# Will this change to a Trainium2 kernel pass its check?

The kernel runs 3 model parts in a row (dcn, ernie, nllbd) on the 8 cores of one Trainium2 chip. It is written with Tile and Bass and kept as a source tree under src/, which a build step joins into one file. The check builds it, runs it in the instruction-level simulator with the race detector on, and compares the outputs with a reference. The source before the change passes.

## The change

~~~diff
--- a/src/common/exchange.py
+++ b/src/common/exchange.py
@@ -21,16 +21,16 @@
         self.sem = dict(zip(landings, cc.sems, strict=True))
         self.arrival: dict[str, float] = {}
         self.rings_free = 0.0
-        self.quiet, self.next_send = 0.0, 0.0
+        self.next_send = 0.0
         self.deferred: list = []
-    def fence(self, behind) -> None:
-        kit = self.kit
-        fence = kit.nc.gpsimd.memset(kit.sb("fence")[:], 0.0)
-        sync = mybir.DependencyInfo(mybir.DependencyClass.Sync, mybir.DependencyReason.DATA)
-        kit.tc.add_manual_dep(fence.ins, behind.ins.name, sync, reason="sends behind a landed exchange")
+    def _touch(self, name: str):
+        some = self.landings[name]
+        while len(some.shape) > 2:
+            some = some[:, 0]
+        return self.kit.nc.gpsimd.tensor_copy(out=self.kit.sb("fence")[:1, :1], in_=some[:1, :1])
     def send_deferred(self) -> None:
         kit, now = self.kit, self.kit.clock.now
-        while self.deferred and (kit.long_done or self.quiet <= now < self.next_send - AHEAD):
+        while self.deferred and (kit.long_done or now < self.next_send - AHEAD):
             name, src, form = self.deferred.pop(0)
             self._send(name, src, form)
     def _send(self, name: str, src, form: dict) -> None:
@@ -46,10 +46,14 @@
             self.send_deferred()
             return
         self._send(name, src, form)
-        if name in self.kit.expected:
-            self.arrival[name] = self.kit.clock.now + self.kit.expected[name]
-        self.quiet = self.arrival[name]
-        self.next_send = self.quiet + self.kit.windows.get(name, 0.0)
+        if name in self.kit.exchanges:
+            took, until = self.kit.exchanges[name]
+            self.arrival[name] = self.kit.clock.now + took
+            self.next_send = self.arrival[name] + until
+            self.kit.event(name, self._touch(name))
+            for send in self.kit.hooks.get(name, []):
+                send()
+            self.send_deferred()
     def gather(self, name: str, src, pattern: str, sizes=None, fill: bool = False) -> None:
         self._broadcast(name, src, fill, repeat=pattern, sizes=sizes)
     def scatter(self, name: str, src, pattern: str, sizes=None, fill: bool = False) -> None:
--- a/src/common/kit.py
+++ b/src/common/kit.py
@@ -16,10 +16,8 @@
         self.arena = Arena(sbuf, psum, slots, stages, SBUF_LIMIT)
         self.stream, self.pipeline = Stream(self, loads), Pipeline(self)
         self.sb, self.ring = self.arena.sb, self.arena.ring
-        self.windows: dict[str, float] = {}
-        self.expected: dict[str, float] = {}
+        self.exchanges: dict[str, tuple] = {}
         self.hooks: dict[str, list] = {}
-        self.landed: list = []
         self.log: list[tuple[str, float]] = []
         self.rank = self.tc.nc.sync.partition_id()
         self.parity = self.rank % 2
@@ -39,13 +37,4 @@
         return self.arena.slots[slot].born in self.entered
     def event(self, name: str, inst=None) -> None:
         self.stream.event(name, inst)
-        if name in self.hooks:
-            self.landed.append((name, inst))
-    def call_hooks(self) -> None:
-        while self.landed:
-            name, inst = self.landed.pop(0)
-            self.net.fence(inst)
-            for send in self.hooks[name]:
-                send()
-        self.net.send_deferred()
 
--- a/src/common/mm.py
+++ b/src/common/mm.py
@@ -9,14 +9,12 @@
     for i, (lhsT, rhs) in enumerate(pairs):
         done.append(nc.tensor.matmul(out, lhsT=lhsT, rhs=rhs, start=first and i == 0, stop=last and i == len(pairs) - 1))
     return done[0]
-def in_units(nc, out, pairs, columns: int, unit: float = 0.9, started=None):
+def in_units(nc, out, pairs, columns: int, unit: float = 0.9):
     pairs = list(pairs)
     step = max(1, round(unit / busy(1, columns)))
     for a in range(0, len(pairs), step):
         part = pairs[a : a + step]
-        first = accumulate(nc, out, part, a == 0, a + step >= len(pairs))
-        if started and a == 0:
-            started(first)
+        accumulate(nc, out, part, a == 0, a + step >= len(pairs))
         yield busy(len(part), columns), 0.0
 def turn(kit, ps, src, rows: int) -> None:
     kit.nc.tensor.transpose(out=ps, in_=src, identity=kit.sb("ident")[:rows, :rows])
@@ -33,9 +31,6 @@
     tokens = ps.shape[0]
     pairs = [(ones[:1, :tokens], row) for row in rows] + [(lhsT(k), weight(k)) for k in range(k_tiles)]
     return accumulate(nc, ps, pairs)
-def scale_rows(kit, weight, k_tiles, gain: str, multiply) -> None:
-    for k in k_tiles:
-        multiply(weight[:, k, :], weight[:, k, :], kit.vec.col(gain, k))
 def warm(kit, microseconds: float) -> None:
     some, n = kit.sb("warm"), 256
     count = int(microseconds / busy(1, n))
--- a/src/common/vectors.py
+++ b/src/common/vectors.py
@@ -47,6 +47,10 @@
         group = self.home[name]
         i = group.at[name] + k
         return self.kit.sb(group.name)[:, i : i + 1]
+    def cols(self, name: str, count: int, tokens: int):
+        group = self.home[name]
+        a = group.at[name]
+        return self.kit.sb(group.name)[:, a : a + count].unsqueeze(2).broadcast_to([P, count, tokens])
     def row(self, name: str, start: int, width: int):
         group = self.home[name]
         a = group.at[name] + start
--- a/src/ernie/enter.py
+++ b/src/ernie/enter.py
@@ -14,14 +14,22 @@
     nc.vector.tensor_tensor(out=ss[:, 0:1], in0=ss[:, 0:1], in1=ss[:, 1:2], op=ALU.add)
     nc.vector.tensor_scalar(out=ss[:, 0:1], in0=ss[:, 0:1], scalar1=1.0 / D, scalar2=EPS, op0=ALU.mult, op1=ALU.add)
     root(kit, ss[:, 0:1], P)
-    yield busy(8, P), 1.0
-    rstd = yield from spread(kit, ring, ss[:, 0:1], kit.sb("ernie.diag")[:], kit.sb("perm32")[:])
-    for part in range(PARTS):
-        cols = slice(part * SHARE, (part + 1) * SHARE)
-        over = rstd[:, cols].unsqueeze(1).broadcast_to([P, KD, SHARE])
-        nc.vector.tensor_tensor(out=kit.sb(f"ernie.hT.{'abc'[part]}")[:], in0=yT[:, :, cols], in1=over, op=ALU.mult)
-        if part == 0:
-            gather(kit, part)
+    gained = kit.sb("ernie.y0g")
+    for cols in (slice(0, SHARE), slice(SHARE, MINE)):
+        over = kit.vec.cols("ernie_g_a", KD, cols.stop - cols.start)
+        nc.vector.tensor_tensor(out=gained[:, :, cols], in0=yT[:, :, cols], in1=over, op=ALU.mult)
+        if cols.start == 0:
+            yield busy(8, P), 1.0
+            rstd = yield from spread(kit, ring, ss[:, 0:1], kit.sb("ernie.diag")[:], kit.sb("perm32")[:])
+            times_rstd(kit, rstd, 0)
+            gather(kit, 0)
+    for part in range(1, PARTS):
+        times_rstd(kit, rstd, part)
+    gather(kit, 1)
+def times_rstd(kit, rstd, part: int) -> None:
+    cols = slice(part * SHARE, (part + 1) * SHARE)
+    over = rstd[:, cols].unsqueeze(1).broadcast_to([P, KD, SHARE])
+    kit.nc.vector.tensor_tensor(out=kit.sb(f"ernie.hT.{'abc'[part]}")[:], in0=kit.sb("ernie.y0g")[:, :, cols], in1=over, op=ALU.mult)
 def gather(kit, part: int) -> None:
     name = "abc"[part]
     kit.net.gather(f"ernie.hT.all.{name}", kit.sb(f"ernie.hT.{name}")[:], "R p k t -> S p R k t", fill=part > 0)
--- a/src/ernie/leave.py
+++ b/src/ernie/leave.py
@@ -4,9 +4,8 @@
     at = lambda name: kit.sb(f"ernie.{name}.{c.name}")
     nc, part, yT, y = kit.nc, at("part.in"), at("yT"), at("y")
     ps = ring.next((P, KD, c.share), F32)
-    landed = lambda inst: kit.event(f"ernie.part.{c.name}", inst)
     pairs = [(kit.sb("ident")[:], part[:, r, :, :]) for r in range(CORES)]
-    yield from in_units(nc, ps[:], pairs, KD * c.share, started=landed)
+    yield from in_units(nc, ps[:], pairs, KD * c.share)
     nc.vector.tensor_tensor(out=yT[:], in0=ps[:], in1=at("x1T")[:], op=ALU.add)
     yield 0.0, 0.8
     back = ring.next((c.share, KD, P), BF16)
--- a/src/ernie/mlp.py
+++ b/src/ernie/mlp.py
@@ -17,9 +17,8 @@
     for m in range(KH):
         ps = ring.next((P, 2, n if 2 * n <= HALF else HALF), F32)[:, :, :n]
         for i, w in enumerate((wg, wu)):
-            landed = (lambda inst: kit.event(f"ernie.h2T.{c.name}", inst)) if m == i == 0 else None
             pairs = [(w[:, k, m * P : (m + 1) * P], every[:, :, k, :]) for k in range(KD)]
-            for unit in in_units(nc, ps[:, i, :], pairs, n, started=landed):
+            for unit in in_units(nc, ps[:, i, :], pairs, n):
                 yield unit
                 settle()
         pending.append((m, ps))
--- a/src/ernie/oproj.py
+++ b/src/ernie/oproj.py
@@ -2,24 +2,23 @@
 from src.common.mm import in_units
 from src.common.norms import end_mean_square, mean_square, spread
 from src.ernie.config import ALL_HEADS, EPS, HEADS
-def run(kit, ring, c, beside=lambda: None):
+def run(kit, ring, c):
     at = lambda name: kit.sb(f"ernie.{name}.{c.name}")
     nc, mix, x1T, h2T = kit.nc, at("mix.in"), at("x1T"), at("h2T")
     wo = [kit.sb(f"ernie.wo.{i}") for i in range(4)]
     ps = ring.next((P, KD, c.share), F32)
     for n in range(KD):
         pairs = [(wo[i // 4][:, i % 4, n * P : (n + 1) * P], mix[:, i // HEADS, i % HEADS, :]) for i in range(ALL_HEADS)]
-        landed = (lambda inst: kit.event(f"ernie.mix.{c.name}", inst)) if n == 0 else None
-        yield from in_units(nc, ps[:, n, :], pairs, max(c.share, 54), started=landed)
+        yield from in_units(nc, ps[:, n, :], pairs, c.share)
     nc.vector.tensor_tensor(out=x1T[:], in0=ps[:], in1=kit.sb("ernie.y0T")[:, :, c.mine], op=ALU.add)
-    beside()
-    yield 0.0, 1.2
+    yield 0.0, 0.9
     ps = ring.next((c.share, 1), F32)
     mean_square(kit, ps[:], x1T[:], at("sq")[:])
     end_mean_square(kit, at("ms")[:], ps[:], EPS)
-    beside()
-    yield 0.3, 1.2
+    gained = at("x1g")
+    nc.vector.tensor_tensor(out=gained[:], in0=x1T[:], in1=kit.vec.cols("ernie_g_m", KD, c.share), op=ALU.mult)
+    yield 0.2, 1.2
     rstd = yield from spread(kit, ring, at("ms")[:], at("diag")[:], kit.sb("ident32")[: c.share, : c.share])
-    nc.vector.tensor_tensor(out=h2T[:], in0=x1T[:], in1=rstd[:].unsqueeze(1).broadcast_to([P, KD, c.share]), op=ALU.mult)
+    nc.vector.tensor_tensor(out=h2T[:], in0=gained[:], in1=rstd[:].unsqueeze(1).broadcast_to([P, KD, c.share]), op=ALU.mult)
     kit.net.gather(f"ernie.h2T.all.{c.name}", h2T[:], "R p k t -> S p R k t", fill=c.fills)
 
--- a/src/ernie/plan.py
+++ b/src/ernie/plan.py
@@ -4,7 +4,7 @@
 from src.common.vectors import Group
 from src.ernie import rope
 from src.ernie.config import A, ALL_HEADS, BLOCKS, C, CHUNKS, HEADS, HIDDEN, MINE, PARTS, QUERIES, TOKENS
-GROUPS = [Group("ernie.cols", {"ernie_g_a": D, "ernie_g_m": D}, "dcn.in", "ernie.norm", "ernie.o.a")]
+GROUPS = [Group("ernie.cols", {"ernie_g_a": D, "ernie_g_m": D}, "dcn.in", "dcn.c2", "ernie.o.c")]
 KH = HIDDEN // P
 WIDE = SHARE * CORES
 def query_slots(q) -> list[Slot]:
@@ -28,6 +28,7 @@
     return [
         Slot(at("mix"), (P, CORES, HEADS, c.share), BF16, first_mix, at("o")),
         Slot(at("x1T"), (P, KD, c.share), F32, at("o"), at("out")),
+        Slot(at("x1g"), (P, KD, c.share), F32, at("o"), at("o")),
         Slot(at("sq"), (P, KD, c.share), BF16, at("o"), at("o")),
         Slot(at("ms"), (c.share, 1), F32, at("o"), at("o")),
         Slot(at("diag"), (c.share, c.share), F32, at("o"), at("o")),
@@ -67,6 +68,7 @@
         Slot("ernie.cosT", (P, TOKENS), BF16, "ernie.norm", qkv),
         Slot("ernie.sinT", (P, TOKENS), BF16, "ernie.norm", qkv),
         Slot("ernie.y0T", (P, KD, MINE), BF16, "ernie.norm", f"ernie.o.{C.name}"),
+        Slot("ernie.y0g", (P, KD, MINE), F32, "ernie.norm", "ernie.norm"),
         Slot("ernie.junk", (P, HALF), BF16, "dcn.c2", "dcn.c2", copies=2),
         Slot("ernie.ss", (P, 2), F32, "dcn.c2", "ernie.norm"),
         Slot("ernie.diag", (P, MINE), F32, "ernie.norm", "ernie.norm"),
--- a/src/ernie/qkv.py
+++ b/src/ernie/qkv.py
@@ -9,17 +9,17 @@
     def of_keys(k: int):
         tokens = every[:, :, k, :]
         return tokens.rearrange("p r (e u) -> p e r u", e=2) if q.part == 0 else tokens
-    def project(weight, rhs, n: int, started=None):
+    def project(weight, rhs, n: int):
         ps = ring.next((P, n), F32)
-        yield from in_units(nc, ps[:], [(weight[:, k, :], rhs(k)) for k in range(KD)], n, started=started)
+        yield from in_units(nc, ps[:], [(weight[:, k, :], rhs(k)) for k in range(KD)], n)
         return ps
     finish = None
-    heads = [(m, wq[:, :, m * P : (m + 1) * P], lambda k: every[:, :, k, q.start : q.start + q.share], q.cols, qT[:, m, q.cols], SCALE) for m in range(HEADS)]
-    keys = [(0, kit.sb("ernie.wk")[:], of_keys, all_cols, kT[:, all_cols], 1.0)]
-    landed = (lambda inst: kit.event(f"ernie.hT.{q.name}", inst)) if q.keys else None
-    for i, (_, weight, rhs, cols, out, scale) in enumerate(keys * q.keys + heads):
+    of_queries = lambda k: every[:, :, k, q.start : q.start + q.share]
+    heads = [(wq[:, :, m * P : (m + 1) * P], of_queries, q.cols, qT[:, m, q.cols], SCALE) for m in range(HEADS)]
+    keys = [(kit.sb("ernie.wk")[:], of_keys, all_cols, kT[:, all_cols], 1.0)]
+    for i, (weight, rhs, cols, out, scale) in enumerate(keys * q.keys + heads):
         n = cols.stop - cols.start
-        ps = yield from project(weight, rhs, n, landed if i == 0 else None)
+        ps = yield from project(weight, rhs, n)
         raw = kit.sb(f"ernie.raw.{q.name}", i)[:, :n]
         nc.scalar.activation(out=raw, in_=ps[:], func=ACT.Copy, scale=scale)
         if finish:
--- a/src/nllbd/enter.py
+++ b/src/nllbd/enter.py
@@ -1,8 +1,9 @@
 from src.common.norms import bn
 from src.nllbd.config import TOKENS
-def run(kit):
+def send(kit):
     kit.net.gather("nllbd.in", kit.sb("ernie.y.a")[:], "R q f -> S (R q) f")
-    first, *_ = [bn(kit, kit.sb("nllbd.in"), TOKENS, "nllbd", part, 2) for part in range(2)]
-    kit.event("nllbd.in", first)
     yield 0.0, 0.0
+def begin(kit) -> None:
+    for part in range(2):
+        bn(kit, kit.sb("nllbd.in"), TOKENS, "nllbd", part, 2)
 
--- a/src/nllbd/residual.py
+++ b/src/nllbd/residual.py
@@ -10,10 +10,8 @@
     for part in range(PARTS):
         a = part * n
         ps = banks[part % 2][:, part // 2 * n : (part // 2 + 1) * n]
-        first = token_major(kit, ps, lambda k: mix[:, k, :], KD, lambda k: weight[:, k, a : a + n], [kit.vec.row(f"nllbd_b_{name}", a, n)])
+        token_major(kit, ps, lambda k: mix[:, k, :], KD, lambda k: weight[:, k, a : a + n], [kit.vec.row(f"nllbd_b_{name}", a, n)])
         nc.vector.tensor_tensor(out=out[:, a : a + n], in0=ps, in1=x[:TOKENS, a : a + n], op=ALU.add)
         bn(kit, out, TOKENS, "nllbd", part, PARTS)
-        if a == 0:
-            kit.event("nllbd.mix.own" if name == "o" else "nllbd.mix.cross", first)
         yield busy(KD + 1, n), 0.0
 
--- a/src/plan.py
+++ b/src/plan.py
@@ -32,12 +32,12 @@
     return [
         *d["c0"], *d["cols"],
         *held("dcn.x", d["d1"][:1]), *d["d1"][1:], *d["d2"][:1], *d["c1"], *d["d2"][1:], *d["d3"], *d["rows"][:1], *d["c2"], *d["rows"][1:],
-        *e["cols"], *e["rope"], *n["vectors"][:1], *n["vectors"][2:], *e["heads"], *n["memory"], *e["out"][:2],
-        *held("ernie.hT.a", e["out"][2:]),
-        *held("ernie.mix.a", n["vectors"][1:2], e["up"], e["down"]),
-        *held("ernie.h2T.a", n["narrow"]),
-        *held("ernie.part.a", n["own"]),
-        *held("nllbd.in", n["cross"], n["mlp"][:1]),
+        *e["cols"], *e["rope"], *n["vectors"][:1], *n["vectors"][2:], *e["heads"], *n["memory"], *e["out"][:1],
+        *held("ernie.hT.all.a", e["out"][1:]),
+        *held("ernie.mix.in.a", n["vectors"][1:2], e["up"], e["down"]),
+        *held("ernie.h2T.all.a", n["narrow"]),
+        *held("ernie.part.in.a", n["own"][:0]),
+        *held("nllbd.in", n["own"], n["cross"], n["mlp"][:1]),
         *held("nllbd.mix.own", n["mlp"][1:]),
     ]
 
--- a/src/schedule.py
+++ b/src/schedule.py
@@ -2,7 +2,7 @@
 from src.common import consts, exchange, outputs
 from src.common.dims import D, SHARE
 from src.common.kit import Kit
-from src.common.mm import scale_rows, warm
+from src.common.mm import warm
 from src.common.vectors import Vectors
 from src.common.weave import Fill, weave
 from src.dcn import cross, deep, pairs, tail
@@ -16,7 +16,7 @@
 from src.nllbd import leave as nllbd_leave
 from src.nllbd import mlp as nllbd_mlp
 OUTPUTS = {"out0": (4, SHARE), "out1.a": (1, SHARE // 2), "out1.e": (1, SHARE // 2), "out1.b": (1, SHARE), "out1.c": (1, SHARE)}
-EXPECTED = {
+EXCHANGES = {
     "ernie.hT.all.a": (9.0, 10.0), "ernie.mix.in.a": (4.5, 7.5), "ernie.h2T.all.a": (5.0, 7.0), "ernie.part.in.a": (5.0, 3.5),
     "nllbd.in": (4.0, 14.0), "nllbd.mix.own": (4.0, 18.0), "nllbd.mix.cross": (4.0, 14.0), "nllbd.hid.all": (9.0, 3.0),
 }
@@ -29,8 +29,8 @@
         with exchange.opened(kit, landings) as kit.net:
             dcn(kit)
             kit.fill = Fill(kit.clock, filling_chain(kit), kit.net.send_deferred)
-            kit.expected, kit.windows = ({name: times[i] for name, times in EXPECTED.items()} for i in range(2))
-            weave(kit.clock, long_chain(kit), kit.fill, lambda us: warm(kit, us), kit.call_hooks, kit.end_long)
+            kit.exchanges = EXCHANGES
+            weave(kit.clock, long_chain(kit), kit.fill, lambda us: warm(kit, us), kit.net.send_deferred, kit.end_long)
             kit.enter("end.fill")
             kit.outputs["out1.c"].send()
             kit.outputs["out1.c"].own()
@@ -76,15 +76,15 @@
     tail.norm(kit)
     rope.double(kit)
     warm(kit, 3.0)
+    kit.vec.turn("ernie.cols", kit.ring(6, 1))
     tail.finish(kit, sums)
 def long_chain(kit):
     high, landed = kit.ring(6, 2), kit.net.landed
     kit.outputs = make_outputs(kit)
     y0, y1a = kit.outputs["out0"], kit.outputs["out1.a"]
     kit.hooks = {
-        "ernie.hT.a": [lambda: ernie_enter.gather(kit, 1)],
-        "ernie.mix.a": [lambda: ernie_enter.gather(kit, 2)],
-        "ernie.h2T.a": [lambda: y0.send(1)],
+        "ernie.mix.in.a": [lambda: ernie_enter.gather(kit, 2)],
+        "ernie.h2T.all.a": [lambda: y0.send(1)],
         "nllbd.in": [lambda: y0.send(1)],
         "nllbd.mix.own": [lambda: y0.send(2), lambda: y1a.send(1)],
     }
@@ -92,9 +92,6 @@
         kit.enter(name)
         yield from chain
     yield from stage("ernie.norm", ernie_enter.run(kit, kit.ring(0, 4)))
-    kit.vec.turn("ernie.cols", kit.ring(6, 1))
-    for name in ("wk", "wq", "wv"):
-        scale_rows(kit, kit.sb(f"ernie.{name}"), range(8), "ernie_g_a", kit.nc.scalar.mul)
     rope.tables(kit, kit.ring(2, 2))
     kit.vec.turn("nllbd.turned", kit.ring(7, 1))
     yield 2.0, 0.0
@@ -104,13 +101,7 @@
     yield from stage("ernie.attn.a", attention.attend(kit, "a", (0,), kit.ring(4, 2), kit.ring(6, 1), kit.ring(7, 1)))
     attention.send(kit, A)
     yield from landed("ernie.mix.in.a", 5.5)
-    to_scale = [(kit.sb(f"ernie.{name}"), k) for name in ("wg", "wu") for k in range(8)]
-    def scale_some(count: int = 4) -> None:
-        for _ in range(min(count, len(to_scale))):
-            weight, k = to_scale.pop(0)
-            scale_rows(kit, weight, [k], "ernie_g_m", kit.nc.vector.tensor_scalar_mul)
-    yield from stage("ernie.o.a", oproj.run(kit, high, A, beside=scale_some))
-    scale_some(16)
+    yield from stage("ernie.o.a", oproj.run(kit, high, A))
     yield from landed("ernie.h2T.all.a", 6.0)
     kit.vec.turn("nllbd.norms", high)
     yield from stage("ernie.up.a", mlp.up(kit, high, A))
@@ -118,8 +109,9 @@
     y0.own()
     yield from landed("ernie.part.in.a", 8.0)
     yield from stage("ernie.out.a", ernie_leave.run(kit, high, A))
-    yield from stage("nllbd.in", nllbd_enter.run(kit))
+    yield from stage("nllbd.in", nllbd_enter.send(kit))
     yield from landed("nllbd.in", 6.0)
+    nllbd_enter.begin(kit)
     yield 0.0, 1.5
     yield from narrow.norm(kit, high, kit.sb("nllbd.in"), "a", parts=2)
     yield from stage("nllbd.qkv", narrow.qkv(kit, high))
~~~

## Review

The diff rewrites the send logic in src/common/exchange.py, replacing the memset fence and its manual dependency with a tensor_copy of the landed tile. Which lines set up landings, semaphores, waits and the fence slot, and how does _send order a remote write?

~~~text
$ cat -n src/common/exchange.py | sed -n '1,80p'
1	from contextlib import contextmanager
2	from concourse import mybir
3	from concourse.libnrt import get_dma_mask_from_physical
4	from concourse.replica_groups import PhysicalAddress, logical_to_physical_core_id
5	from src.common.dims import CORES, GROUPS
6	POOL = mybir.EngineType.Pool
7	FIXED, RATE = 3.0, 0.15e6
8	AHEAD = 2.0
9	ALL_ENGINES = 16
10	def address(arm, rank: int):
11	    logical = arm.logical - arm.logical % CORES + rank
12	    return PhysicalAddress.from_phys(logical_to_physical_core_id(logical, arm.node_id_4), node_id=arm.node_id_4)
13	def target(arm, rank: int) -> dict:
14	    pa = address(arm, rank)
15	    return {"pid": pa.pnc, "routing_id": pa.rid, "dma_engine_mask": get_dma_mask_from_physical(arm.pa.phys, pa.phys)}
16	def incoming(arm, rank: int) -> int:
17	    return get_dma_mask_from_physical(address(arm, rank).phys, arm.pa.phys).bit_count()
18	class Exchange:
19	    def __init__(self, kit, cc, landings: dict):
20	        self.kit, self.cc, self.landings = kit, cc, landings
21	        self.sem = dict(zip(landings, cc.sems, strict=True))
22	        self.arrival: dict[str, float] = {}
23	        self.rings_free = 0.0
24	        self.quiet, self.next_send = 0.0, 0.0
25	        self.deferred: list = []
26	    def fence(self, behind) -> None:
27	        kit = self.kit
28	        fence = kit.nc.gpsimd.memset(kit.sb("fence")[:], 0.0)
29	        sync = mybir.DependencyInfo(mybir.DependencyClass.Sync, mybir.DependencyReason.DATA)
30	        kit.tc.add_manual_dep(fence.ins, behind.ins.name, sync, reason="sends behind a landed exchange")
31	    def send_deferred(self) -> None:
32	        kit, now = self.kit, self.kit.clock.now
33	        while self.deferred and (kit.long_done or self.quiet <= now < self.next_send - AHEAD):
34	            name, src, form = self.deferred.pop(0)
35	            self._send(name, src, form)
36	    def _send(self, name: str, src, form: dict) -> None:
37	        out, sem = self.landings[name], self.sem[name]
38	        inc = self.cc.remote_dma_broadcast_einops(out, src, remote_sem=sem, **form)
39	        self.cc.wait_inc(sem, inc, acquire=[out])
40	        start = max(self.kit.clock.now, self.rings_free)
41	        self.rings_free = start + out.nbytes() / RATE
42	        self.arrival[name] = self.rings_free + FIXED
43	    def _broadcast(self, name: str, src, fill: bool, **form) -> None:
44	        if fill:
45	            self.deferred.append((name, src, form))
46	            self.send_deferred()
47	            return
48	        self._send(name, src, form)
49	        if name in self.kit.expected:
50	            self.arrival[name] = self.kit.clock.now + self.kit.expected[name]
51	        self.quiet = self.arrival[name]
52	        self.next_send = self.quiet + self.kit.windows.get(name, 0.0)
53	    def gather(self, name: str, src, pattern: str, sizes=None, fill: bool = False) -> None:
54	        self._broadcast(name, src, fill, repeat=pattern, sizes=sizes)
55	    def scatter(self, name: str, src, pattern: str, sizes=None, fill: bool = False) -> None:
56	        self._broadcast(name, src, fill, rearrange=pattern, sizes=sizes)
57	    def landed(self, name: str, share: float = 0.0):
58	        while name not in self.arrival:
59	            self.send_deferred()
60	            assert name in self.arrival or not self.kit.long_done, f"{name} is never sent"
61	            if name not in self.arrival:
62	                yield 0.0, 1.0, 0.0
63	        yield from self.kit.clock.until(self.arrival[name], share)
64	    def swap_pairs(self, name: str, pieces: list) -> None:
65	        out, sem = self.landings[name], self.sem[name]
66	        for arm in self.kit.tc.SwitchCoreId([POOL]):
67	            for piece, src in pieces:
68	                self.cc.remote_dma(piece(out), src, remote_sem=sem, **target(arm, arm.logical % CORES ^ 1))
69	        self.cc.wait_inc(sem, ALL_ENGINES * len(pieces), acquire=[out])
70	    def to_first(self, name: str, piece, src) -> None:
71	        sem = self.sem[name]
72	        for arm in self.kit.tc.SwitchCoreId([POOL]):
73	            rank = arm.logical % CORES
74	            if rank:
75	                self.cc.remote_dma(piece(rank), src, remote_sem=sem, **target(arm, 0))
76	        self.rings_free = max(self.kit.clock.now, self.rings_free) + (CORES - 1) * src.nbytes() / RATE
77	    def end_first(self, name: str, pieces: int) -> None:
78	        out, sem = self.landings[name], self.sem[name]
79	        for arm in self.kit.tc.SwitchCoreId([POOL]):
80	            if arm.logical % CORES == 0:
~~~

Lines 36-39 of src/common/exchange.py show _send following its broadcast with a wait that acquires the landing, and lines 26-30 the memset fence ordered by a manual dependency; the fence slot's shape was not shown. The vectors hunk adds cols, and the plan and schedule hunks move turn of ernie.cols. What does turn read, write and allocate, and when must its group be loaded?

~~~text
$ cat -n src/common/vectors.py | sed -n '1,62p'
1	from dataclasses import dataclass
2	from src.common.arena import Slot
3	from src.common.dims import BF16, F32, P
4	from src.common.stream import Load
5	@dataclass(frozen=True)
6	class Group:
7	    name: str
8	    vectors: dict
9	    born: str
10	    turned: str
11	    dies: str
12	    @property
13	    def unit(self) -> int:
14	        return P if self.turned else 1
15	    @property
16	    def at(self) -> dict[str, int]:
17	        places, place = {}, 0
18	        for name, length in self.vectors.items():
19	            places[name] = place
20	            place += length // self.unit
21	        return places
22	    @property
23	    def size(self) -> int:
24	        return sum(self.vectors.values()) // self.unit
25	    def slots(self) -> list[Slot]:
26	        if not self.turned:
27	            return [Slot(self.name, (1, self.size), BF16, self.born, self.dies)]
28	        raw = Slot(f"{self.name}.raw", (self.size, P), BF16, self.born, self.turned)
29	        return [raw, Slot(self.name, (P, self.size), F32, self.turned, self.dies)]
30	    def load(self) -> Load:
31	        def part(name: str):
32	            a, n = self.at[name], self.vectors[name] // self.unit
33	            if self.turned:
34	                return lambda tile: tile[a : a + n, :], lambda kit: kit.ins[name].rearrange("(k p) -> k p", p=P)
35	            return lambda tile: tile[:, a : a + n], lambda kit: kit.ins[name].unsqueeze(0)
36	        return Load(f"{self.name}.raw" if self.turned else self.name, tuple(part(name) for name in self.vectors))
37	class Vectors:
38	    def __init__(self, kit, groups: list[Group]):
39	        self.kit, self.groups = kit, {g.name: g for g in groups}
40	        self.home = {name: g for g in groups for name in g.vectors}
41	    def turn(self, group: str, ring) -> None:
42	        kit, n = self.kit, self.groups[group].size
43	        ps = ring.next((P, n), BF16)
44	        kit.nc.tensor.transpose(out=ps[:], in_=kit.sb(f"{group}.raw")[:], identity=kit.sb("ident")[:n, :n])
45	        kit.nc.vector.tensor_copy(out=kit.sb(group)[:], in_=ps[:])
46	    def col(self, name: str, k: int):
47	        group = self.home[name]
48	        i = group.at[name] + k
49	        return self.kit.sb(group.name)[:, i : i + 1]
50	    def row(self, name: str, start: int, width: int):
51	        group = self.home[name]
52	        a = group.at[name] + start
53	        return self.kit.sb(group.name)[:, a : a + width]
~~~

Lines 41-45 of src/common/vectors.py show turn taking one bank from a ring, transposing the raw tile on the tensor engine and copying on the vector engine; lines 28-29 show the gain tile born at the turned stage, now dcn.c2. How does src/common/arena.py, imported at line 2 there, place slots and banks between those stages?

~~~text
$ cat -n src/common/arena.py | sed -n '1,80p'
1	from dataclasses import dataclass
2	from src.common.dims import BANK, BANKS, P, size_of
3	ALIGN = 32
4	MARGINS = ((16.0, 20.0), (12.0, 15.0), (8.0, 15.0), (5.0, 12.0), (1.0, 10.0))
5	@dataclass(frozen=True)
6	class Stage:
7	    name: str
8	    start: float
9	    end: float
10	    fills: bool = False
11	@dataclass(frozen=True)
12	class Slot:
13	    name: str
14	    shape: tuple
15	    dtype: object
16	    born: str
17	    dies: str
18	    copies: int = 1
19	    @property
20	    def stride(self) -> int:
21	        n = size_of(self.dtype)
22	        for d in self.shape[1:]:
23	            n *= d
24	        return -(-n // ALIGN) * ALIGN
25	    @property
26	    def nbytes(self) -> int:
27	        return self.stride * self.copies
28	def place(slots: list[Slot], stages: list[Stage], margins=MARGINS[-1]) -> tuple[dict[str, int], int]:
29	    near, far = margins
30	    at = {s.name: (i, s) for i, s in enumerate(stages)}
31	    life = {}
32	    for s in slots:
33	        (a, born), (b, dies) = at[s.born], at[s.dies]
34	        assert s.name not in life and born.start <= dies.end, s.name
35	        life[s.name] = (a, born, b, dies)
36	    def before(x, y) -> bool:
37	        (_, _, end, dies), (start, born, _, _) = x, y
38	        if dies.fills == born.fills:
39	            return end < start and dies.end + near <= born.start
40	        return dies.end + far <= born.start
41	    def apart(x, y) -> bool:
42	        return before(x, y) or before(y, x)
43	    done: list[tuple[int, int, tuple]] = []
44	    offsets = {}
45	    for slot in sorted(slots, key=lambda s: (-s.nbytes, life[s.name][0], life[s.name][2])):
46	        mine = life[slot.name]
47	        busy = sorted((lo, hi) for lo, hi, other in done if not apart(mine, other))
48	        start = 0
49	        for lo, hi in busy:
50	            if start + slot.nbytes <= lo:
51	                break
52	            start = max(start, hi)
53	        offsets[slot.name] = start
54	        done.append((start, start + slot.nbytes, mine))
55	    return offsets, max(hi for _, hi, _ in done)
56	class Ring:
57	    def __init__(self, arena: "Arena", first: int, count: int):
58	        assert first + count <= BANKS
59	        self.arena, self.first, self.count, self.turn = arena, first, count, 0
60	    def next(self, shape, dtype, name: str = "ps"):
61	        nbytes = size_of(dtype)
62	        for d in shape[1:]:
63	            nbytes *= d
64	        wide = -(-nbytes // BANK)
65	        if self.turn % self.count + wide > self.count:
66	            self.turn = 0
67	        bank = self.first + self.turn % self.count
68	        self.turn = (self.turn + wide) % self.count
69	        return self.arena.bank(bank, shape, dtype, name)
70	class Arena:
71	    def __init__(self, sbuf, psum, slots: list[Slot], stages: list[Stage], limit: int):
72	        self.sbuf, self.psum = sbuf, psum
73	        self.slots = {s.name: s for s in slots}
74	        for margins in MARGINS:
75	            self.offsets, self.total = place(slots, stages, margins)
76	            if self.total <= limit:
77	                break
78	        assert self.total <= limit, f"the plan takes {self.total} bytes of a partition, {limit} are there"
79	        self.tiles: dict[tuple[str, int], object] = {}
80	    def sb(self, name: str, copy: int = 0):
~~~

Lines 36-40 of src/common/arena.py compare two tiles by the planned times of their stages with a margin, and by stage order too where both or neither of the stages fill; lines 65-69 give banks by the ring's position and the tile's width. The moved turn of ernie.cols in src/schedule.py uses bank 6. Which stage is entered there, and which dcn rings cover bank 6 while sums is still pending for tail.finish?

~~~text
$ cat -n src/schedule.py | sed -n '24,103p'
24	    with tc.sbuf_pool(name="sbuf", bufs=1) as sbuf, tc.psum_pool(name="psum", bufs=1) as psum, tc.manual_schedule():
25	        kit = Kit(tc, ins, outs, sbuf, psum, plan.STAGES, plan.slots(), plan.loads())
26	        kit.vec = Vectors(kit, plan.GROUPS)
27	        landings = {name: kit.sb(name)[:] for name in plan.LANDINGS}
28	        landings |= {name: outputs.landing(kit, name, *sizes) for name, sizes in OUTPUTS.items()}
29	        with exchange.opened(kit, landings) as kit.net:
30	            dcn(kit)
31	            kit.fill = Fill(kit.clock, filling_chain(kit), kit.net.send_deferred)
32	            kit.expected, kit.windows = ({name: times[i] for name, times in EXPECTED.items()} for i in range(2))
33	            weave(kit.clock, long_chain(kit), kit.fill, lambda us: warm(kit, us), kit.call_hooks, kit.end_long)
34	            kit.enter("end.fill")
35	            kit.outputs["out1.c"].send()
36	            kit.outputs["out1.c"].own()
37	            nllbd_leave.finish(kit)
38	            kit.outputs["out1.c"].finish(fence=True)
39	        kit.enter("end")
40	        print("LOG", kit.clock.now, [(n, round(t, 1)) for n, t in kit.log])
41	def make_outputs(kit) -> dict:
42	    y0, ya, yb, yc = (kit.sb(name) for name in ("dcn.y", "ernie.y.a", "ernie.y.b", "ernie.y.c"))
43	    half, out = SHARE // 2, lambda name, *args, **more: outputs.Output(kit, name, *args, **more)
44	    every = [
45	        out("out0", y0[:], 0, 0, blocks=4, pieces=4),
46	        out("out1.a", ya[:], 1, 0, part=(1, 2)),
47	        out("out1.e", yb[:half, :], 1, 0, part=(0, 2)),
48	        out("out1.b", yb[half:, :], 1, 1),
49	        out("out1.c", yc[:], 1, 2),
50	    ]
51	    return {o.name: o for o in every}
52	def dcn(kit) -> None:
53	    consts.make(kit)
54	    dcn_enter.load(kit)
55	    kit.enter("dcn.in")
56	    warm(kit, 5.0)
57	    turns = kit.ring(2, 4)
58	    dcn_enter.turned(kit, turns, 0)
59	    kit.enter("dcn.c0")
60	    tiles = cross.start(kit, kit.ring(0, 2))
61	    dcn_enter.turned(kit, turns, 1)
62	    dcn_enter.own_channels(kit)
63	    kit.vec.turn("dcn.cols", kit.ring(6, 1))
64	    cross.run(kit, 0, tiles)
65	    kit.enter("dcn.d1")
66	    deep.first(kit, kit.ring(2, 4))
67	    kit.enter("dcn.d2")
68	    sums = deep.start_second(kit, kit.ring(2, 2))
69	    kit.enter("dcn.c1")
70	    cross.run(kit, 1, pairs.banks(kit.ring(0, 2), 4))
71	    deep.second(kit, sums)
72	    kit.enter("dcn.d3")
73	    sums = deep.last(kit, kit.ring(4, 4))
74	    kit.enter("dcn.c2")
75	    tail.cross(kit, kit.ring(0, 4))
76	    tail.norm(kit)
77	    rope.double(kit)
78	    warm(kit, 3.0)
79	    tail.finish(kit, sums)
80	def long_chain(kit):
81	    high, landed = kit.ring(6, 2), kit.net.landed
82	    kit.outputs = make_outputs(kit)
83	    y0, y1a = kit.outputs["out0"], kit.outputs["out1.a"]
84	    kit.hooks = {
85	        "ernie.hT.a": [lambda: ernie_enter.gather(kit, 1)],
86	        "ernie.mix.a": [lambda: ernie_enter.gather(kit, 2)],
87	        "ernie.h2T.a": [lambda: y0.send(1)],
88	        "nllbd.in": [lambda: y0.send(1)],
89	        "nllbd.mix.own": [lambda: y0.send(2), lambda: y1a.send(1)],
90	    }
91	    def stage(name: str, chain):
92	        kit.enter(name)
93	        yield from chain
94	    yield from stage("ernie.norm", ernie_enter.run(kit, kit.ring(0, 4)))
95	    kit.vec.turn("ernie.cols", kit.ring(6, 1))
96	    for name in ("wk", "wq", "wv"):
97	        scale_rows(kit, kit.sb(f"ernie.{name}"), range(8), "ernie_g_a", kit.nc.scalar.mul)
98	    rope.tables(kit, kit.ring(2, 2))
99	    kit.vec.turn("nllbd.turned", kit.ring(7, 1))
100	    yield 2.0, 0.0
101	    yield from stage("nllbd.mem", memory.turned(kit, kit.ring(0, 4)))
102	    yield from landed("ernie.hT.all.a")
103	    yield from stage("ernie.qkv.a", qkv.run(kit, kit.ring(4, 4), QUERIES["a"]))
~~~

Line 73 of src/schedule.py gives deep.last banks 4 to 7, and its sums pass to tail.finish at line 79; the hunk puts the turn in bank 6 just before that, at stage dcn.c2. Which banks does sums hold after deep.last in src/dcn/deep.py?

~~~text
$ cat -n src/dcn/deep.py | sed -n '1,56p'
1	from src.common.dims import ACT, F32, HALF, KD, P
2	from src.common.mm import accumulate
3	from src.dcn.config import WHO
4	from src.dcn.pairs import banks, begin, crossed, fills
5	from src.dcn.plan import KH, KO
6	def _relu(kit, name: str, tiles: list, filling, out, bias: str, sources: list) -> None:
7	    def empty(i: int):
8	        for j in range(2):
9	            n = 2 * i + j
10	            last = kit.nc.scalar.activation(out=out[:, :, n, :], in_=tiles[i][:, j], func=ACT.Relu, bias=kit.vec.col(bias, n), scale=1.0)
11	        return last
12	    kit.pipeline.run(name, kit.nc.scalar, filling, empty, [*sources, out, kit.sb("dcn.cols"), *tiles])
13	def first(kit, ring) -> None:
14	    xT, out = kit.sb("dcn.xT"), kit.sb("dcn.h1T")
15	    weights = [kit.sb(f"dcn.d1.{half}") for half in range(2)]
16	    tiles = banks(ring, KH)
17	    def filling():
18	        for i, tile in enumerate(tiles):
19	            w, n0 = weights[i // 2], 2 * (i % 2)
20	            terms = [(lambda n, k=k: w[:, k, (n0 + n) * P : (n0 + n + 1) * P], xT[:, :, k, :]) for k in range(KD)]
21	            yield from fills(kit, [tile], terms)
22	    _relu(kit, "dcn_d1", tiles, filling(), out, "dcn_b_d1", [xT, *weights])
23	    kit.net.swap_pairs("dcn.h1T.other", crossed(out))
24	def _second(kit, part: int) -> list:
25	    w, hidden = kit.sb(f"dcn.d2.{part}"), kit.sb(("dcn.h1T", "dcn.h1T.other")[part])
26	    return [(lambda n, k=k: w[:, k, n * P : (n + 1) * P], hidden[:, :, k, :]) for k in range(KH)]
27	def start_second(kit, ring) -> list:
28	    tiles = banks(ring, KO)
29	    begin(kit, tiles, _second(kit, 0))
30	    return tiles
31	def second(kit, tiles: list) -> None:
32	    touched = [kit.sb("dcn.h1T.other"), kit.sb("dcn.d2.1")]
33	    _relu(kit, "dcn_d2", tiles, fills(kit, tiles, _second(kit, 1), starts=False), kit.sb("dcn.h2T"), "dcn_b_d2", touched)
34	def last(kit, ring) -> list:
35	    nc, h2T, out = kit.nc, kit.sb("dcn.h2T"), kit.sb("dcn.sum.out")
36	    own = []
37	    for who in reversed(range(WHO)):
38	        for half in range(2):
39	            cols = slice(half * HALF, (half + 1) * HALF)
40	            ps = ring.next((P, HALF), F32)
41	            pairs = [(h2T[:, who, k, :], kit.sb(f"dcn.d3.{half}")[:, k, :]) for k in range(KO)]
42	            if who:
43	                accumulate(nc, ps[:], pairs)
44	                copy = nc.vector.tensor_copy if half else nc.scalar.copy
45	                copy(out=out[:, cols], in_=ps[:])
46	            else:
47	                rows = [kit.vec.row(name, half * HALF, HALF) for name in ("dcn_b_n", "dcn_b_d3")]
48	                accumulate(nc, ps[:], [(kit.sb("ones")[:1, :], row) for row in rows] + pairs, last=False)
49	                own.append(ps)
50	        if who:
51	            kit.net.swap_pairs("dcn.sum.in", [(lambda landing: landing, out[:])])
52	    return own
~~~

Lines 37-49 of src/dcn/deep.py keep two F32 tiles of width HALF in own, left open with last=False; if WHO is 2 and HALF fills one bank, the ring from bank 4 puts own in banks 6 and 7. What does tail.finish, named at src/schedule.py line 79, do with sums, and does tail.norm touch them earlier?

~~~text
$ cat -n src/dcn/tail.py | sed -n '1,60p'
1	from concourse import bass
2	from src.common.dims import ACT, ALU, F32, HALF, P
3	from src.common.mm import accumulate, token_major
4	from src.common.norms import bn, bn_end
5	from src.dcn.config import EPS
6	from src.dcn.plan import KO
7	HALVES = [slice(half * HALF, (half + 1) * HALF) for half in range(2)]
8	def cross(kit, ring) -> None:
9	    nc, x, x3, n = kit.nc, kit.sb("dcn.x"), kit.sb("dcn.x3"), HALF // 2
10	    own, other = kit.sb("dcn.x2T")[:, 0], kit.sb("dcn.x2T.other")
11	    x2T = lambda k: own[:, k, :] if k < KO else other[:, k - KO, :]
12	    back = ring.next((P, 2, KO, P), F32)
13	    products = [ring.next((P, 2, n), F32) for _ in HALVES]
14	    for k in range(KO):
15	        accumulate(nc, back[:, 0, k, :], [(x2T(k), kit.sb("ident")[:])])
16	    for quarter in range(4):
17	        half, part = divmod(quarter, 2)
18	        cols, within = slice(quarter * n, (quarter + 1) * n), slice(part * n, (part + 1) * n)
19	        ps, w = products[quarter % 2][:, half, :], kit.sb(f"dcn.c2.{half}")
20	        token_major(kit, ps, x2T, 2 * KO, lambda k: w[:, k, within], [kit.vec.row("dcn_b_c2", quarter * n, n)])
21	        nc.vector.tensor_tensor(out=x3[:, cols], in0=ps, in1=x[:, cols], op=ALU.mult)
22	        if quarter == 0:
23	            for k in range(KO):
24	                accumulate(nc, back[:, 1, k, :], [(x2T(KO + k), kit.sb("ident")[:])])
25	        which = kit.parity_dve if half == 0 else 1 - kit.parity_dve
26	        turned = back[:, bass.ds(which, 1), 2 * part : 2 * part + 2, :].rearrange("p h a b -> p (h a b)")
27	        nc.vector.tensor_tensor(out=x3[:, cols], in0=x3[:, cols], in1=turned, op=ALU.add)
28	        bn(kit, x3, P, "dcn", quarter, 4)
29	def norm(kit) -> None:
30	    mean, _ = bn_end(kit, P, "dcn", EPS, 4)
31	    for cols in HALVES:
32	        x3 = kit.sb("dcn.x3")[:, cols]
33	        kit.nc.vector.scalar_tensor_tensor(out=x3, in0=x3, scalar=mean, in1=kit.sb("dcn.gain")[:, cols], op0=ALU.subtract, op1=ALU.mult)
34	def finish(kit, sums) -> None:
35	    nc, x3, y, ident = kit.nc, kit.sb("dcn.x3"), kit.sb("dcn.y"), kit.sb("ident")
36	    for half, (cols, ps) in enumerate(zip(HALVES, sums)):
37	        accumulate(nc, ps[:], [(ident[:], kit.sb("dcn.sum.in")[:, cols])], first=False)
38	        nc.vector.scalar_tensor_tensor(out=y[:, cols], in0=x3[:, cols], scalar=kit.sb("dcn.rstd")[:], in1=ps[:], op0=ALU.mult, op1=ALU.add)
39	        junk, total = kit.sb("ernie.junk", half)[:], kit.sb("ernie.ss")[:, half : half + 1]
40	        if half:
41	            nc.vector.scalar_tensor_tensor(out=junk, in0=y[:, cols], scalar=1.0, in1=y[:, cols], op0=ALU.mult, op1=ALU.mult, accum_out=total)
42	        else:
43	            nc.scalar.activation(out=junk, in_=y[:, cols], func=ACT.Square, accum_out=total)
~~~

Lines 37-49 of src/dcn/deep.py leave open whether sums lies in bank 6, since WHO and HALF were not shown. Which values do WHO, HALF, BANK and BANKS have, which decides the bank of each own tile?

~~~text
$ grep -rnE '\b(WHO|HALF|BANK|BANKS|SHARE|MINE|KD|KO|D)\b.*=|def size_of|def bank' src
src/ernie/config.py:4:MINE = PARTS * SHARE
src/ernie/plan.py:70:        Slot("ernie.junk", (P, HALF), BF16, "dcn.c2", "dcn.c2", copies=2),
src/ernie/plan.py:83:        "out": [blocks(f"ernie.wo.{i}", "ernie_w_o", ALL_HEADS // 4, 0, D, row=i * 4 * P) for i in range(4)],
src/ernie/leave.py:9:    yield from in_units(nc, ps[:], pairs, KD * c.share, started=landed)
src/ernie/enter.py:15:    nc.vector.tensor_scalar(out=ss[:, 0:1], in0=ss[:, 0:1], scalar1=1.0 / D, scalar2=EPS, op0=ALU.mult, op1=ALU.add)
src/ernie/qkv.py:14:        yield from in_units(nc, ps[:], [(weight[:, k, :], rhs(k)) for k in range(KD)], n, started=started)
src/ernie/oproj.py:23:    nc.vector.tensor_tensor(out=h2T[:], in0=x1T[:], in1=rstd[:].unsqueeze(1).broadcast_to([P, KD, c.share]), op=ALU.mult)
src/nllbd/mlp.py:13:    channel_major(kit, ring, lambda k, n: w[:, k, n * P : (n + 1) * P], KD, KH, lambda k: hT[:, k, :], TOKENS, evict, per_bank=KH // 2)
src/nllbd/plan.py:14:    return [Slot(f"nllbd.{n}", (P, KD, P), BF16, "ernie.o.a" if last != "ckv" else "dcn.c2", f"nllbd.{last}") for n, last in narrow.items()] + [
src/dcn/config.py:5:WHO = 2
src/dcn/plan.py:7:KO, KH = OWN // P, HIDDEN // P
src/dcn/plan.py:29:        Slot("dcn.part", (P, 2, WHO, TOKENS), F32, "dcn.c0", "dcn.c1", copies=2),
src/dcn/pairs.py:3:def banks(ring, n_tiles: int) -> list:
src/common/arena.py:88:    def bank(self, bank: int, shape, dtype, name: str):
src/common/arena.py:90:        return self.psum.tile(list(shape), dtype, offset=bank * BANK, name=name)
src/common/dims.py:5:SHARE = 32
src/common/dims.py:7:D = 1024
src/common/dims.py:8:KD = D // P
src/common/dims.py:9:BANK = 2048
src/common/dims.py:10:BANKS = 8
src/common/dims.py:11:HALF = 512
src/common/dims.py:18:def size_of(dtype) -> int:
src/common/norms.py:44:    kit.nc.vector.tensor_scalar(out=total, in0=ps, scalar1=1.0 / D, scalar2=eps, op0=ALU.mult, op1=ALU.add)
~~~

Lines 9 and 11 of src/common/dims.py (BANK 2048, HALF 512), line 5 of src/dcn/config.py (WHO 2) and lines 34-38 of src/dcn/tail.py show sums in banks 6 and 7, used after the moved turn takes bank 6 by explicit offset (line 90 of src/common/arena.py). What do the library and pages say of a tile placed on one still in use?

~~~text
$ grep -rnE 'deadlock|overlap.*(tile|alloc|release)|(tile|alloc|release).*overlap|manual_schedule|released? tile|after release|use.after' docs
(library or docs, not printed)
~~~

The grep pointed to line 48 of docs/trainium-docs/programming-models/02-tile.md for tiles placed by hand and to line 184 for the manual schedule that keeps written order. How does Tile treat a later use of an older tile whose bytes a newer tile has taken: a wait that cannot be met, or an unguarded access?

~~~text
$ cat -n docs/trainium-docs/programming-models/02-tile.md | sed -n '44,60p'
(library or docs, not printed)
~~~

Line 48 of docs/trainium-docs/programming-models/02-tile.md says a hand-placed tile's first write waits for the last use of earlier tiles on its bytes, which puts the turn behind tail.finish, written later on the same engine. How do the Tile sources determine that last use and report a wait that cannot end?

~~~text
$ grep -rnE '[Dd]eadlock|last use|last_use|release.*(wait|alloc)|wait.*release' lib/concourse
(library or docs, not printed)
~~~

Lines 119-146 of lib/concourse/tile_scheduler.py hold tile_raise_deadlock, which ends in a DeadlockException unless the hook that it calls beforehand raises an exception of its own; how the last use is computed was not shown there. The turn also moved ahead of ernie.norm, and the held names that the plan hunk changes are now names of landings, which the changed _broadcast passes to kit.event. When does src/common/stream.py, imported in src/common/vectors.py line 4, issue a load relative to its reader?

~~~text
$ cat -n src/common/stream.py | sed -n '1,80p'
1	from dataclasses import dataclass
2	from concourse import mybir
3	from src.common.dims import spans
4	RING = 8
5	PACKET = 1 << 18
6	@dataclass(frozen=True)
7	class Load:
8	    slot: str
9	    parts: tuple
10	    after: str = ""
11	class Stream:
12	    def __init__(self, kit, loads: list[Load]):
13	        self.kit, self.waiting, self.count = kit, list(loads), 0
14	        self.sems = [kit.tc.alloc_semaphore(f"stream{i}") for i in range(RING)]
15	        self.seen: dict[str, object] = {}
16	    def pump(self) -> None:
17	        kit = self.kit
18	        while self.waiting:
19	            load = self.waiting[0]
20	            if not kit.born(load.slot) or (load.after and load.after not in self.seen):
21	                return
22	            self.waiting.pop(0)
23	            self.issue(load)
24	    def issue(self, load: Load) -> None:
25	        kit, tile, sem = self.kit, self.kit.sb(load.slot), self.sems[self.count % RING]
26	        self.count += 1
27	        parts = [(part(tile), source(kit)) for part, source in load.parts]
28	        parts = [piece for out, src in parts for piece in packets(out, src)]
29	        with kit.tc.tile_critical(name=load.slot.replace(".", "_"), done={(sem, 16 * len(parts)): [tile]}):
30	            for out, src in parts:
31	                kit.nc.sync.dma_start(out=out, in_=src).then_inc(sem, 16)
32	            section = kit.tc.active_crit_inst
33	        if load.after and self.seen[load.after]:
34	            sync = mybir.DependencyInfo(mybir.DependencyClass.Sync, mybir.DependencyReason.DATA)
35	            kit.tc.add_manual_dep(section, self.seen[load.after], sync, reason="load held back for an exchange")
36	    def event(self, name: str, inst=None) -> None:
37	        self.seen[name] = inst.ins.name if inst is not None else ""
38	        self.pump()
39	def packets(out, src) -> list:
40	    if out.shape[0] != 128 or len(out.shape) < 3:
41	        return [(out, src)]
42	    step = max(1, PACKET * out.shape[1] // out.nbytes())
43	    return [(out[:, a : a + n], src[:, a : a + n]) for a, n in spans(out.shape[1], step)]
44	def whole(slot: str, source, after: str = "") -> Load:
45	    return Load(slot, ((lambda tile: tile[:], source),), after)
46	def blocks(slot: str, name: str, k_tiles: int, first: int, width: int, row: int = 0) -> Load:
47	    def source(kit):
48	        rows = kit.ins[name][row : row + k_tiles * 128, first : first + width]
49	        return rows.rearrange("(k p) n -> p k n", p=128)
50	    return whole(slot, source)
~~~

The old plan's byte total was not shown. Open hazards are SBUF room for ernie.y0g and ernie.x1g, the raw load's issue order, and the gpsimd tensor_copy that stands ahead of hook sends. The PSUM hazard is worked through on read lines. Does the run stop on the wait between the moved turn and tail.finish?

## Verdict

1. The change moves turn of ernie.cols, on kit.ring(6, 1), from after ernie.norm to just before tail.finish.
2. src/schedule.py line 73 gives deep.last banks 4 to 7. With WHO 2 (src/dcn/config.py line 5) and HALF 512 in F32, one BANK of 2048 bytes (src/common/dims.py lines 9 and 11), deep.py lines 37-49 put who 1 in banks 4 and 5 and own in banks 6 and 7, left open by last=False.
3. Line 37 of src/dcn/tail.py adds to sums and line 38 reads them. Before the change, the turn came after that, so bank 6 was free.
4. Now vectors.py lines 43-44 place a tile in bank 6 (arena.py lines 67 and 90) and transpose into it first. By line 48 of 02-tile.md that first write waits for the old tile's last use, in tail.finish. Line 24 of src/schedule.py keeps written order on every engine (02-tile.md line 184), so the matmul of finish stands behind the transpose on the tensor engine. Each waits on the other: a deadlock at build.
5. Still open: SBUF room for y0g and x1g, the raw load's order, and the gpsimd copy that waits for a landing ahead of the hook sends. These weigh less, because no line that was read makes them fire. An SBUF overflow would stop the build first (arena.py line 78).

Forecast: deadlock.

## The check

~~~text
tile_stack_dcn_ernie_nllbd.py: 41 modules, 1704 lines
E   concourse.bass_interp.DeadlockException: Deadlock detected!
E   Tile ps_3909 (needed by I-3910, InstMatmult from src/common/vectors.py:44) is waiting for a slot of tag 'offset=12288 bytes=2048 bufs=1 align_bytes=32' of pool 'psum' (bufs=1); all of that tag's slots are held by ps_3776.
E   If the tiles on a line above must be live at the same time, raise bufs= for their tag or give some of them another tag.
E   If tiles on the same bytes must be live at the same time, give one of them other bytes, for example with offset= or a larger ring window.
Core 0 deadlocked waiting for tile slot ps_3909 (space=PSUM, bytes=262144, tag=Some("offset=12288 bytes=2048 bufs=1 align_bytes=32_psum_98")) in I-3910
(cores stuck: [0]; every core's waits and its program are in check.log)
1 failed
~~~

## Finding the cause

The output shows the tile needed at src/common/vectors.py line 44 waiting for offset 12288, which is six banks of 2048 bytes, held by ps_3776. The who 1 tiles of deep.last in banks 4 and 5 are copied out by src/dcn/deep.py lines 42-45. Which rings and banks does the rest of src/ take, so that a free one can be picked?

~~~text
$ grep -rnE 'kit\.ring\(|arena\.bank\(|\.bank\(|psum\.tile' src
src/schedule.py:57:    turns = kit.ring(2, 4)
src/schedule.py:60:    tiles = cross.start(kit, kit.ring(0, 2))
src/schedule.py:63:    kit.vec.turn("dcn.cols", kit.ring(6, 1))
src/schedule.py:66:    deep.first(kit, kit.ring(2, 4))
src/schedule.py:68:    sums = deep.start_second(kit, kit.ring(2, 2))
src/schedule.py:70:    cross.run(kit, 1, pairs.banks(kit.ring(0, 2), 4))
src/schedule.py:73:    sums = deep.last(kit, kit.ring(4, 4))
src/schedule.py:75:    tail.cross(kit, kit.ring(0, 4))
src/schedule.py:79:    kit.vec.turn("ernie.cols", kit.ring(6, 1))
src/schedule.py:82:    high, landed = kit.ring(6, 2), kit.net.landed
src/schedule.py:94:    yield from stage("ernie.norm", ernie_enter.run(kit, kit.ring(0, 4)))
src/schedule.py:95:    rope.tables(kit, kit.ring(2, 2))
src/schedule.py:96:    kit.vec.turn("nllbd.turned", kit.ring(7, 1))
src/schedule.py:98:    yield from stage("nllbd.mem", memory.turned(kit, kit.ring(0, 4)))
src/schedule.py:100:    yield from stage("ernie.qkv.a", qkv.run(kit, kit.ring(4, 4), QUERIES["a"]))
src/schedule.py:101:    yield from stage("ernie.attn.a", attention.attend(kit, "a", (0,), kit.ring(4, 2), kit.ring(6, 1), kit.ring(7, 1)))
src/schedule.py:135:    low, most, landed = kit.ring(0, 4), kit.ring(0, 5), kit.net.landed
src/schedule.py:141:    low_attention = kit.ring(0, 4), kit.ring(4, 1), kit.ring(5, 1)
src/common/mm.py:38:        ps = kit.arena.bank(WARM_BANK, (P, n), F32, "ps_warm")
src/common/arena.py:69:        return self.arena.bank(bank, shape, dtype, name)
src/common/arena.py:90:        return self.psum.tile(list(shape), dtype, offset=bank * BANK, name=name)
~~~

The output names bank 6 as held, and warm(kit, 3.0) runs just before the turn in the schedule hunk. Which PSUM bank does warm write, and does rope.double take any bank?

~~~text
$ grep -rnE 'def warm|def double|warm.*bank|"warm"|ps_3776|ps_3909' src
src/ernie/rope.py:8:def double(kit) -> None:
src/common/mm.py:34:def warm(kit, microseconds: float) -> None:
src/common/mm.py:35:    some, n = kit.sb("warm"), 256
src/common/consts.py:17:        Slot("warm", (P, 256), BF16, first, last),
src/common/consts.py:22:    nc.vector.memset(kit.sb("warm")[:], 0.0)
~~~

The lists show the dcn rings of lines 73, 75 and 79 of src/schedule.py and warm at line 38 of src/common/mm.py on WARM_BANK, with rope.double at line 8 of src/ernie/rope.py; its body was not shown. Does warm complete its tile, so that bank 4 would be reusable even if WARM_BANK is 4?

~~~text
$ cat -n src/common/mm.py | sed -n '1,44p'
1	from src.common.dims import F32, HALF, P
2	CYCLE = 1 / 1950
3	LEAST = 0.026
4	WARM_BANK = 5
5	def busy(count: int, columns: int) -> float:
6	    return count * max(LEAST, columns * CYCLE)
7	def accumulate(nc, out, pairs, first: bool = True, last: bool = True):
8	    done, pairs = [], list(pairs)
9	    for i, (lhsT, rhs) in enumerate(pairs):
10	        done.append(nc.tensor.matmul(out, lhsT=lhsT, rhs=rhs, start=first and i == 0, stop=last and i == len(pairs) - 1))
11	    return done[0]
12	def in_units(nc, out, pairs, columns: int, unit: float = 0.9):
13	    pairs = list(pairs)
14	    step = max(1, round(unit / busy(1, columns)))
15	    for a in range(0, len(pairs), step):
16	        part = pairs[a : a + step]
17	        accumulate(nc, out, part, a == 0, a + step >= len(pairs))
18	        yield busy(len(part), columns), 0.0
19	def turn(kit, ps, src, rows: int) -> None:
20	    kit.nc.tensor.transpose(out=ps, in_=src, identity=kit.sb("ident")[:rows, :rows])
21	def channel_major(kit, ring, weight, k_tiles: int, n_tiles: int, rhs, tokens: int, evict, per_bank: int = 0) -> None:
22	    per_bank = per_bank or max(1, HALF // tokens)
23	    for n0 in range(0, n_tiles, per_bank):
24	        ps = ring.next((P, per_bank, tokens), F32)
25	        for n in range(n0, min(n0 + per_bank, n_tiles)):
26	            accumulate(kit.nc, ps[:, n - n0, :], [(weight(k, n), rhs(k)) for k in range(k_tiles)])
27	        for n in range(n0, min(n0 + per_bank, n_tiles)):
28	            evict(n, ps[:, n - n0, :])
29	def token_major(kit, ps, lhsT, k_tiles: int, weight, rows=()):
30	    nc, ones = kit.nc, kit.sb("ones")
31	    tokens = ps.shape[0]
32	    pairs = [(ones[:1, :tokens], row) for row in rows] + [(lhsT(k), weight(k)) for k in range(k_tiles)]
33	    return accumulate(nc, ps, pairs)
34	def warm(kit, microseconds: float) -> None:
35	    some, n = kit.sb("warm"), 256
36	    count = int(microseconds / busy(1, n))
37	    if count > 0:
38	        ps = kit.arena.bank(WARM_BANK, (P, n), F32, "ps_warm")
39	        accumulate(kit.nc, ps[:], [(some[:, :P], some[:])] * count)
~~~

rope.double stands at line 8 of src/ernie/rope.py and runs between tail.norm and the moved turn. Do its lines take a PSUM bank that would stand in the way of a turn in bank 4?

~~~text
$ cat -n src/ernie/rope.py | sed -n '1,30p'
1	from src.common.dims import ALU, F32, P
2	from src.common.mm import accumulate
3	from src.common.stream import Load
4	def load() -> Load:
5	    def part(i: int, name: str):
6	        return lambda tile: tile[:, i, :, :], lambda kit: kit.ins[name].rearrange("(j p) e -> p j e", p=P)
7	    return Load("ernie.cs", (part(0, "ernie_cos"), part(1, "ernie_sin")))
8	def double(kit) -> None:
9	    for b in range(2):
10	        kit.nc.gpsimd.tensor_copy(out=kit.sb("ernie.cs2")[:, :, :, :, b], in_=kit.sb("ernie.cs")[:])
11	def tables(kit, ring) -> None:
12	    nc, twice = kit.nc, kit.sb("ernie.cs2")
13	    for i, name in enumerate(("ernie.cosT", "ernie.sinT")):
14	        for first, count in ((0, 2), (2, 4)):
15	            ps = ring.next((P, count, P), F32)
16	            for j in range(count):
17	                accumulate(nc, ps[:, j, :], [(twice[:, i, first + j, :, :].rearrange("p e b -> p (e b)"), kit.sb("ident")[:])])
18	            out, flat = kit.sb(name)[:, first * P : (first + count) * P], ps[:].rearrange("p a b -> p (a b)")
19	            if first:
20	                nc.vector.tensor_copy(out=out, in_=flat)
21	            else:
22	                for parity in range(2):
23	                    nc.vector.tensor_copy(out=out[:, (1 - parity) * P : (2 - parity) * P], in_=flat[:, parity::2])
24	def turn_pairs(kit, ring, raw, out, cols, name: str, turn: int):
25	    nc, n = kit.nc, cols.stop - cols.start
26	    a, b = (kit.sb(f"ernie.rope.{name}", turn + i)[:, :n] for i in range(2))
27	    nc.vector.tensor_tensor(out=a, in0=raw, in1=kit.sb("ernie.cosT")[:, cols], op=ALU.mult)
28	    nc.vector.tensor_tensor(out=b, in0=raw, in1=kit.sb("ernie.sinT")[:, cols], op=ALU.mult)
29	    def finish() -> None:
30	        ps = ring.next((P, n), F32)
~~~

Line 4 of src/common/mm.py sets WARM_BANK to 5, and rope.double at lines 8-10 of src/ernie/rope.py takes no bank, so bank 4 holds only the copied-out who 1 tile of deep.last. Does the kernel build and pass with the turn of ernie.cols in bank 4?

The message says that ps_3909, first written by the transpose at src/common/vectors.py line 44, waits for offset 12288, which is bank 6 at 2048 bytes a bank, held by ps_3776. In src/dcn/deep.py lines 37-49, deep.last on banks 4 to 7 puts the who 1 tiles in banks 4 and 5 and the two own tiles in 6 and 7. The own tiles stay open until tail.finish adds to them and reads them (src/dcn/tail.py lines 37-38). The change put the turn of ernie.cols on kit.ring(6, 1) at src/schedule.py line 79, before tail.finish. In the written order that the manual schedule keeps, the transpose stands ahead of the matmul that leads to the release it waits for.

~~~diff
--- a/src/schedule.py
+++ b/src/schedule.py
@@ -76,7 +76,7 @@
     tail.norm(kit)
     rope.double(kit)
     warm(kit, 3.0)
-    kit.vec.turn("ernie.cols", kit.ring(6, 1))
+    kit.vec.turn("ernie.cols", kit.ring(4, 1))
     tail.finish(kit, sums)
 def long_chain(kit):
     high, landed = kit.ring(6, 2), kit.net.landed
~~~

The build should get past the transpose, since the bank 4 tile of deep.last has its last use in the scalar copy at src/dcn/deep.py lines 44-45, written before the turn. The run then likely passes; the load order of the raw tile and the new gpsimd copies remain less certain.

~~~text
tile_stack_dcn_ernie_nllbd.py: 41 modules, 1704 lines
Relative error of output 0 in the simulator: 3.301e-03
Relative error of output 1 in the simulator: 4.395e-03
Relative error of output 2 in the simulator: 5.441e-03
1 passed
~~~

## Why

In src/dcn/deep.py, deep.last leaves its two own tiles open in banks 6 and 7 for tail.finish, which adds to them and reads them (src/dcn/tail.py, lines 37-38). The change moved the turn of ernie.cols ahead of tail.finish and kept it in bank 6. Its transpose (src/common/vectors.py, line 44) therefore waited for a tile whose remaining matmul was written after it on the tensor engine, under tc.manual_schedule(). Tile's scheduler reported the deadlock at the build: ps_3909 waiting at offset 12288, held by ps_3776. With only the ring changed to bank 4, whose deep.last tile is copied out by an instruction written before the turn, the kernel passed. Across these runs, the turn failed in bank 6 when written ahead of tail.finish, and held in bank 6 when written after it or in bank 4 when written ahead.

Read before the verdict: src/common/exchange.py:1-80, src/common/vectors.py:1-62, src/common/arena.py:1-80, src/schedule.py:24-103, src/dcn/deep.py:1-56, src/dcn/tail.py:1-60, docs/trainium-docs/programming-models/02-tile.md:44-60, src/common/stream.py:1-80.
